# Will this change to a Trainium2 kernel pass its check?

The kernel runs 4 model parts in a row (falcon, t5enc, olmo, t5dec) on the 8 cores of one Trainium2 chip. It is written with Tile and Bass and kept as a source tree under src/, which a build step joins into one file. The check builds it, runs it in the instruction-level simulator with the race detector on, and compares the outputs with a reference. The source before the change passes.

## The change

~~~diff
--- a/src/olmo/layer.py
+++ b/src/olmo/layer.py
@@ -25,7 +25,7 @@
     def __init__(self, program, ins, out):
         super().__init__(program, ins, out, PLAN)
         self.sc, self.pr, self.pn, self.pts, self.x2ps, self.yn = {}, {}, {}, {}, {}, {}
-        self.gu, self.fs, self.gu_fresh, self.ys = {}, {}, set(), []
+        self.w, self.gu, self.fs, self.gu_fresh, self.ys = {}, {}, {}, set(), []
     def load_tables(self):
         with self.nc.allow_non_contiguous_dma(reason="rows of 128 bytes"):
             self.stream(table_loads(self), together=True, name="olmo_tables")
@@ -43,8 +43,6 @@
     def qkv(self, x):
         self.xT, self.xown = [t.rearrange("p (k t) -> p k t", t=P) for t in x.tiles], x.own
         attention_tiles(self)
-        self.gate_up = gate_up_loads(self)
-        self.stream(self.gate_up[:GATE_UP_EARLY], in_flight=IN_FLIGHT, name="olmo_gate_up")
         self.nc.scalar.preload_act_table_set("natural_log_exp_and_others")
         q0 = self.bank(0, [P, CW], F32, "q0")
         project(self, q0, "w_q", 0)
@@ -65,6 +63,8 @@
     def attention(self, fill):
         fill(0, 7)
         qk_scales(self, 6)
+        self.gate_up = gate_up_loads(self)
+        self.stream(self.gate_up[:GATE_UP_EARLY], behind=self.ex.arrived["ssq"], name="olmo_gate_up")
         for i in range(NT):
             scale_keys(self, i)
         for i in range(NT):
--- a/src/olmo/plan.py
+++ b/src/olmo/plan.py
@@ -13,7 +13,7 @@
     "mix_all0": 32, "mix_all1": 36, "y_all0": 40, "y_all1": 44.125, "y_own0": 48.25, "y_own1": 48.78125, "ssq_all": 49.5,
     **{f"{name}{i}": 66 + 4 * i + n for n, name in enumerate(TABLES) for i in range(NT)},
     "wd0": 58, "wd1": 66, "wd2": 148, "wd3": 196,
-    "sel4": 90.78125,
+    "sel4": 202,
     "ang": 163.0625, "gq": 203.5, "gk": 204, "ga": 95, "gm": 95.5,
     "wo0": 91, "wo1": 81.75, "late": 96,
     **{f"w{name}{n}": at + 4 * j for n, at in enumerate((50, 58, 132, 140, 96, 104)) for j, name in enumerate("gu")},
@@ -25,7 +25,7 @@
 SLOTS = 7
 LATE_SLOTS = 2
 IN_FLIGHT = 4
-GATE_UP_EARLY = 4
+GATE_UP_EARLY = 2
 def name_slots(ex):
     for name in ("ssq", "mix0", "mix1", "y1"):
         ex.slot(name)
@@ -51,7 +51,7 @@
     angles = [Load(ang, by_tile(ins[m][:, :]), ang[:, j, :, :]) for j, m in enumerate(("cos", "sin"))]
     return [*gains, Load(s.tile("gm", [P, CW]), blocks), *angles]
 def qkv_loads(s):
-    s.w, loads = {}, []
+    loads = []
     for m in ("w_q", "w_k", "w_v"):
         src, s.w[m] = s.ins[m].rearrange("(r p i) n -> p r i n", p=P, i=2), {}
         for h in range(2):
--- a/src/schedule.py
+++ b/src/schedule.py
@@ -7,7 +7,7 @@
 from src.t5dec.layer import Decoder
 from src.t5enc.config import input_shard_spec as spec_t5enc
 from src.t5enc.layer import Encoder
-from src.t5enc.plan import LATE_SLOTS
+from src.t5enc.plan import FIRST_SLOTS, LATE_SLOTS
 LAYERS = {
     "falcon": (Falcon, spec_falcon),
     "t5enc": (Encoder, spec_t5enc),
@@ -50,13 +50,13 @@
             olmo.down_product(load_more=t5dec.load_more)
         with stage("olmo.final_rows"):
             x = olmo.final_rows(begin_next=t5dec.begin, load_more=t5dec.load_rest)
-    with t5dec.exchange(olmo.late_landings(), LATE_SLOTS_OLMO):
+    with t5dec.exchange([*olmo.late_landings(), *t5enc.first_landings()], LATE_SLOTS_OLMO + FIRST_SLOTS):
         with stage("olmo.late_rows"):
             olmo.late_rows(t5dec.ex)
         with stage("t5dec.self_attention"):
             t5dec.self_attention(x)
         with stage("t5dec.cross_attention"):
-            x2 = t5dec.cross_attention()
+            x2 = t5dec.cross_attention(t5enc.send_first)
         with stage("t5dec.feed_forward"):
             t5dec.feed_forward(x2)
 
--- a/src/t5dec/layer.py
+++ b/src/t5dec/layer.py
@@ -44,7 +44,8 @@
         self.stream(cross_loads(self), behind=self.ex.arrived[f"mem{OWN_TILES - 1}"], desc=BUSY, name="t5dec_cross")
         self.stream(hidden_loads(self, DOWN_AHEAD), desc=FREE, name="t5dec_up")
         self._project_self()
-    def cross_attention(self):
+    def cross_attention(self, send_first):
+        send_first(self.ex)
         self.ex.settle("shared")
         cross_attention(self)
         self.keep_warm(WARM_MIX2, 3)
--- a/src/t5dec/plan.py
+++ b/src/t5dec/plan.py
@@ -14,8 +14,9 @@
     "g_a_row": 84, "g_c_row": 84, "g_m_row": 84.5,
     "mix1_all": 0, "u1_all": 4, "mix2_all": 8, "u2_all": 12, "outg": 16, "hid_all": 74,
     "kT": 28, "hT": 40, "v": 44,
+    "co_sq": 92, "co_row": 92.5, "x2n": 93, "rsb3": 94, **{f"hid{n}": 94.25 + 0.25 * n for n in range(1, 5)}, "res": 95.5,
 }
-SHELVES = ((48, 58), (166, 172), (96, 104))
+SHELVES = ((48, 58), (166, 172))
 PLAN = Plan(PLACES, SHELVES, dict(units=(1, 0)))
 SLOTS = 3 + 4 + 1 + 5 + 4 + 1 + 2
 def landing_tiles(st):
--- a/src/t5enc/ffn.py
+++ b/src/t5enc/ffn.py
@@ -1,6 +1,6 @@
 from src.common.arena import flat
 from src.common.handover import rows_to_owners
-from src.common.hw import CW, P, tokens
+from src.common.hw import CW, ENG, N_CORES, P, tokens
 from src.common.order import let_sync_see
 from src.common.products import (
     accumulate, evacuate, gelu, onto_every, onto_halves, onto_tokens, plus, times, times_rows, transpose_blocks,
@@ -80,14 +80,20 @@
     transpose_blocks(e, turned, [out[:, m, :] for m in range(2)])
     evacuate(e, "act", rows[:].rearrange("t (q m) -> t m q", m=2), turned)
     rows_to_owners(e.ex, ("own", i), e.own_rows[:, i, :], rows[:], settle=group_of(i))
-    e.ex.to_rank0(("rows", i), rows_view(e, i), [(slice(0, CW), rows[:])], own=True, settle="rows")
 def store_out(e, i):
-    if i < HANDED:
-        e.arrive("out", i, [out_view(e, i)], hold=True)
     e.store(e.out[i * P : (i + 1) * P, :], flat(rows_view(e, i)))
-    if i == NT - 1:
-        return
-    seen = [rows_view(e, i)] + [out_view(e, i), hid_view(e, i)] * (i < HANDED)
+    if i < NT - 1:
+        let_sync_see(e, [rows_view(e, i)], one_by_one=True)
+def send_first_rows(e):
+    def store(lo, hi):
+        for i in range(HANDED):
+            dst = e.out[i * P : (i + 1) * P, :].rearrange("(r t) (b c) -> (t b) r c", r=N_CORES, b=N_CORES)
+            e.nc.sync.dma_start(dst, e.first_rows[:, :, i * CW : (i + 1) * CW])
+    pieces, engines = [(slice(0, HANDED * CW), flat(e.own_rows))], (ENG.Pool, ENG.SP)
+    e.ex.to_rank0("first", e.first_rows, pieces, store=store, own=True, settle="first", engines=engines)
+def await_out(e, i):
+    e.arrive("out", i, [out_view(e, i)], hold=True)
+    seen = [out_view(e, i), hid_view(e, i)]
     if i == 0:
         seen += [mix_view(e, n) for n in range(NT)] + [t[:] for t in (*e.xy, *e.ssq)]
     let_sync_see(e, seen, one_by_one=True)
--- a/src/t5enc/layer.py
+++ b/src/t5enc/layer.py
@@ -11,7 +11,9 @@
 from src.t5enc.config import (
     ATTENTION, DH, FEED_FORWARD, HANDED, HAND_OVER, LATE, LATE_ROWS, NF, NT, START,
 )
-from src.t5enc.ffn import down, ffn_unit, ffn_up, hand_out, send_hid, send_out, store_out
+from src.t5enc.ffn import (
+    await_out, down, ffn_unit, ffn_up, hand_out, send_first_rows, send_hid, send_out, store_out,
+)
 from src.t5enc.oproj import ffn_columns, ffn_row, ffn_stats, project_o, residual_t, send_xy
 from src.t5enc.plan import (
     O_BANK, PLAN, PT_BANKS, RINGS, SCRATCH, SLOTS, S_BANKS, ZONE, attention_tiles, bias_loads, down_loads,
@@ -79,6 +81,12 @@
     def store_late_rows(self):
         for i in range(HANDED, NT):
             store_out(self, i)
+    def first_landings(self):
+        return [self.tile("first_rows", [P, 8, HANDED * CW])]
+    def send_first(self, ex):
+        self.ex = ex
+        with self.nc.named_scope("t5enc.first_rows"):
+            send_first_rows(self)
     def _constants(self):
         nc = self.nc
         self.consts.make_late()
@@ -156,7 +164,7 @@
         def load(n):
             self.load_next[n](self.ex.arrived.get(("out", 1)))
         return {
-            "F": up, "G": unit, "Z": lambda i: send_hid(self, i), "D": dn, "W": lambda i: store_out(self, i), "L": load,
+            "F": up, "G": unit, "Z": lambda i: send_hid(self, i), "D": dn, "W": lambda i: await_out(self, i), "L": load,
             "I": load_down,
         }
 
--- a/src/t5enc/plan.py
+++ b/src/t5enc/plan.py
@@ -19,6 +19,7 @@
     "xyp0": 89, "xyp1": 89.5, "xyp2": 90, "sq0": 90.5, "sq1": 91, "sq2": 91.5,
     "w_o": 188, "v": 196, "xres": 199.0625, "own_rows": 204.5,
     **{f"hid{n}": 76 + 1.25 * n for n in range(N_SEND)}, **{f"outp{n}": 79.75 + 0.5 * n for n in range(N_OUT)},
+    "first_rows": 96,
     **{f"gu{n}": 81.75 + 0.5 * n for n in range(N_GU)}, **{f"gl{n}": 83.25 + 0.25 * n for n in range(N_GU)},
     **{f"rb2_{n}": 84 + 0.5 * n for n in range(2)}, **{f"sst{n}": 85 + 0.5 * n for n in range(2)},
 }
@@ -33,7 +34,8 @@
 SCRATCH = PT_O + N_PT * T * 2
 LATE_HID = (NT - 2, NT - 1)
 LATE_SLOTS = len(LATE_HID) + NT - HANDED + 3
-SLOTS = 3 * NT - len(LATE_HID) + len(SSQ_GROUPS) + 3 * HANDED + 3
+FIRST_SLOTS = 2
+SLOTS = 3 * NT - len(LATE_HID) + len(SSQ_GROUPS) + 2 * HANDED + 2
 def slots(landed):
     return flat(landed).rearrange("p (k t) -> p k t", t=P)
 def mix_view(e, i):
@@ -46,7 +48,7 @@
 def out_view(e, i):
     return view(e.scratch, OUT_O + 4096 * i, [8, CW])
 def rows_view(e, i):
-    return view(e.scratch, OUT_O + 4096 * (i if i >= HANDED else i + HANDED), [8, CW])
+    return view(e.scratch, OUT_O + 4096 * i, [8, CW])
 def ssq_group(i):
     return next(n for n, group in enumerate(SSQ_GROUPS) if i in group)
 def ssq_view(e, i):
~~~

## Review

This first look lists the files of the source tree, to learn where exchange and the memory plan are defined.

~~~text
$ wc -l src/*
     1 src/NAME
   206 src/build.py
    83 src/common/arena.py
    35 src/common/constants.py
   158 src/common/exchange.py
    15 src/common/handover.py
    24 src/common/hw.py
    32 src/common/norms.py
    22 src/common/order.py
   131 src/common/planner.py
    78 src/common/products.py
    75 src/common/program.py
    48 src/common/routes.py
    43 src/common/sections.py
    24 src/common/softmax.py
    52 src/common/stream.py
   115 src/falcon/attention.py
    21 src/falcon/config.py
   113 src/falcon/constants.py
    67 src/falcon/layer.py
    54 src/falcon/ln1.py
    91 src/falcon/mlp.py
    70 src/falcon/oproj.py
    32 src/falcon/output.py
    24 src/falcon/plan.py
   145 src/falcon/qkv.py
     7 src/main.py
    58 src/olmo/attention.py
    25 src/olmo/config.py
    57 src/olmo/ffn.py
    42 src/olmo/final.py
   179 src/olmo/layer.py
    46 src/olmo/oproj.py
    90 src/olmo/plan.py
    46 src/olmo/qkv.py
    61 src/schedule.py
    38 src/t5dec/config.py
    97 src/t5dec/cross_attention.py
    69 src/t5dec/ffn.py
    75 src/t5dec/layer.py
    48 src/t5dec/memory.py
    52 src/t5dec/plan.py
    42 src/t5dec/project.py
   110 src/t5dec/self_attention.py
    46 src/t5enc/attention.py
    37 src/t5enc/config.py
    93 src/t5enc/ffn.py
   161 src/t5enc/layer.py
    49 src/t5enc/oproj.py
   103 src/t5enc/plan.py
    42 src/t5enc/qkv.py
  3432 total
~~~

The list showed that exchange code lies in src/common/exchange.py with 158 lines. This look is to find how slots work.

~~~text
$ cat -n src/common/exchange.py | sed -n '1,80p'
1	from contextlib import contextmanager
2	from concourse import bass
3	from src.common.arena import flat
4	from src.common.hw import ENG, N_CORES, WHOLE_CHIP
5	from src.common.routes import arms, engines_to, mask_of
6	COLUMNS = dict(repeat="R p f -> S p R f")
7	ROWS = dict(repeat="R p f -> S (R p) f")
8	SPREAD = dict(repeat="R (i j) f -> S (R i) (j f)", sizes={"i": 16, "j": 8})
9	TO_OWNERS = dict(rearrange="R (S t) c -> S (t R) c")
10	class Group:
11	    def __init__(self, slot):
12	        self.slot, self.due, self.sources = slot, [0] * N_CORES, [[] for _ in range(N_CORES)]
13	class Exchange:
14	    def __init__(self, tc, cc, number):
15	        self.tc, self.nc, self.cc, self.number = tc, tc.nc, cc, number
16	        self._free, self._slots, self._groups, self._due = iter(cc.sems), {}, {}, {}
17	        self.arrived = {}
18	    def slot(self, name):
19	        if name not in self._slots:
20	            self._slots[name] = next(self._free)
21	        return self._slots[name]
22	    def share(self, name, other):
23	        self._slots[name] = self._slots[other]
24	    def _owe(self, name, counts):
25	        due = self._due.setdefault(name, [0] * N_CORES)
26	        for rank, count in counts:
27	            due[rank] += count
28	    def _group(self, name):
29	        if name not in self._groups:
30	            self._groups[name] = Group(self.slot(("settle", name)))
31	        return self._groups[name]
32	    def _key(self, name):
33	        return f"sent{self.number}" + ("" if name is None else f".{name}")
34	    def covered(self, inst, name=None):
35	        reason = "the arrivals cover this core's own block"
36	        self.tc.declare_no_dep(inst.ins, group=self._key(name), reason=reason)
37	        return inst
38	    def broadcast(self, name, dst, src, *, settle=None, **pattern):
39	        group = self._group(settle) if settle else None
40	        count = self.cc.remote_dma_broadcast_einops(
41	            dst, src, remote_sem=self.slot(name), local_sem=group and group.slot, **pattern
42	        )
43	        self._owe(name, [(rank, count) for rank in range(N_CORES)])
44	        for rank in range(N_CORES) if group else ():
45	            group.due[rank] += self.nc.gpsimd.remote_dma_broadcast_local_sem_inc
46	            group.sources[rank].append(src)
47	        for key in (self._key(None), self._key(name)):
48	            self.tc.add_to_no_dep_group(key, self.cc.last_trigger.ins)
49	    def gather(self, name, dst, src, *, settle=None, **pattern):
50	        self.broadcast(name, dst, src, settle=settle, **pattern)
51	        self.arrive(name, [dst])
52	    def _post(self, arm, name, moves, group):
53	        to = [[(*arm.to(rank, engines), dst) for rank, dst in dsts] for engines, _, dsts in moves]
54	        local = group and group.slot
55	        if len(moves) == 1 and len(to[0]) == 1:
56	            (engines, src, _), [[(pnc, rid, dst)]] = moves[0], to
57	            return self.cc.remote_dma(
58	                dst, src, remote_sem=self.slot(name), local_sem=local, pid=pnc, routing_id=rid,
59	                dma_engine_mask=mask_of(engines),
60	            )
61	        return self.cc.remote_dma_fused(
62	            [
63	                bass.RemoteDMATransfer(
64	                    dma_engine_mask=mask_of(engines), srcs=[src],
65	                    dsts=[bass.Dst(dst, rid=rid, pnc=pnc, write_sem=self.slot(name).sem) for pnc, rid, dst in dsts],
66	                )
67	                for (engines, src, _), dsts in zip(moves, to)
68	            ],
69	            local_sem=local,
70	        )
71	    def send(self, name, plan, *, settle=None, apart=False):
72	        group = self._group(settle) if settle else None
73	        plans = [plan(rank) for rank in range(N_CORES)]
74	        for rank, moves in enumerate(plans):
75	            used = [e for lane, _, _ in moves for e in lane]
76	            assert len(used) == len({*used}), (rank, used)
77	            for lane, src, dsts in moves:
78	                self._owe(name, [(to, len(lane)) for to, _ in dsts])
79	                if group:
80	                    group.due[rank] += len(lane)
~~~

The file list gave exchange.py 158 lines, so its second half is needed with the first. This look is to find the rest of the exchange: who sends, who waits and what settle clears.

~~~text
$ cat -n src/common/exchange.py | sed -n '81,158p'
81	                    group.sources[rank].append(src)
82	        for arm in arms(self.tc):
83	            if plans[arm.rank]:
84	                sent = self._post(arm, name, plans[arm.rank], group)
85	                if apart:
86	                    self.tc.declare_no_dep(sent.ins, group=self._key(None), reason="it shares no bytes with them")
87	    def deliver(self, name, plan, tiles, **how):
88	        self.send(name, plan, **how)
89	        self.arrive(name, tiles)
90	    @property
91	    def last_send(self):
92	        return self.cc.last_trigger
93	    def arrive(self, name, tiles, *, rank=None, hold=False):
94	        due = self._due[name]
95	        if rank is None:
96	            assert len({*due}) == 1 and due[0], (name, due)
97	        count = due[rank or 0]
98	        marker = self.cc.wait_inc(self.slot(name), count, acquire=[t[:] for t in tiles], block_collective=hold)
99	        if rank is None:
100	            del self._due[name]
101	        self.arrived[name] = marker
102	        return marker
103	    def settle(self, name):
104	        group = self._groups[name]
105	        due, sources = group.due, group.sources
106	        group.due, group.sources = [0] * N_CORES, [[] for _ in range(N_CORES)]
107	        if len({*due}) == 1:
108	            every = []
109	            for ap in (ap for one in sources for ap in one):
110	                if not any(ap is one for one in every):
111	                    every.append(ap)
112	            if due[0]:
113	                self.cc.wait_inc(group.slot, due[0], acquire_for_writing=every, block_collective=True)
114	            return
115	        for arm in arms(self.tc):
116	            if due[arm.rank]:
117	                self.cc.wait_inc(
118	                    group.slot, due[arm.rank], acquire_for_writing=sources[arm.rank], block_collective=True
119	                )
120	    def to_rank0(
121	        self, name, tile, pieces, cuts=((0, N_CORES),), *, store=None, own=False, lanes=None, settle=None,
122	        engines=(ENG.Pool,), last=True,
123	    ):
124	        slot_of = {rank: (name, n) for n, (lo, hi) in enumerate(cuts) for rank in range(lo, hi)}
125	        lanes = lanes or [engines_to(rank, 0) for rank in range(N_CORES)]
126	        group = self._group(settle) if settle else None
127	        senders = range(0 if own else 1, N_CORES)
128	        for rank in senders:
129	            self._owe(slot_of[rank], [(0, len(pieces) * len(lanes[rank]))])
130	            for _, src in pieces if group else ():
131	                group.due[rank] += len(lanes[rank])
132	                group.sources[rank].append(src)
133	        for arm in arms(self.tc, engines):
134	            for cols, src in pieces if arm.rank in senders else ():
135	                move = (lanes[arm.rank], src, [(0, tile[:, arm.rank, cols])])
136	                self._post(arm, slot_of[arm.rank], [move], group)
137	            for n, (lo, hi) in enumerate(cuts) if arm.rank == 0 and last else ():
138	                if any(self._due.get((name, n), ())):
139	                    self.arrive((name, n), [tile[:, lo:hi, :]], rank=0)
140	                if store:
141	                    store(lo, hi)
142	        for n in range(len(cuts)) if last else ():
143	            self._due.pop((name, n), None)
144	    def close(self):
145	        for name in self._groups:
146	            self.settle(name)
147	        assert not self._due, f"never awaited: {self._due}"
148	        assert next(self._free, None) is None, "more slots than names"
149	@contextmanager
150	def opened(program, slots, landings):
151	    tc = program.tc
152	    program.blocks += 1
153	    with tc.collective(replica_groups=WHOLE_CHIP, sems=slots, shared_outs=[t[:] for t in landings]) as cc:
154	        ex = Exchange(tc, cc, program.blocks)
155	        yield ex
156	        ex.close()
157	def gather_slots(ex, name, dst, src, settle=None):
158	    ex.gather(name, flat(dst), flat(src), settle=settle, **SPREAD)
~~~

exchange.py line 148 demands that names use all slots, so counts matter. This look is to find in which block the T5 encoder opens its exchange and how the schedule orders late rows.

~~~text
$ cat -n src/schedule.py | sed -n '1,61p'
1	from src.falcon.config import input_shard_spec as spec_falcon
2	from src.falcon.layer import Falcon
3	from src.olmo.config import input_shard_spec as spec_olmo
4	from src.olmo.layer import Olmo
5	from src.olmo.plan import LATE_SLOTS as LATE_SLOTS_OLMO
6	from src.t5dec.config import input_shard_spec as spec_t5dec
7	from src.t5dec.layer import Decoder
8	from src.t5enc.config import input_shard_spec as spec_t5enc
9	from src.t5enc.layer import Encoder
10	from src.t5enc.plan import LATE_SLOTS
11	LAYERS = {
12	    "falcon": (Falcon, spec_falcon),
13	    "t5enc": (Encoder, spec_t5enc),
14	    "olmo": (Olmo, spec_olmo),
15	    "t5dec": (Decoder, spec_t5dec),
16	}
17	def shard_spec():
18	    return {f"{name}_{k}": v for name, (_, spec) in LAYERS.items() for k, v in spec().items()}
19	def make_layers(program, ins, outs):
20	    for (name, (layer, _)), out in zip(LAYERS.items(), outs):
21	        yield layer(program, {k.removeprefix(name + "_"): v for k, v in ins.items() if k.startswith(name + "_")}, out)
22	def run(program, ins, outs):
23	    falcon, t5enc, olmo, t5dec = make_layers(program, ins, outs)
24	    stage = program.nc.named_scope
25	    with falcon.exchange_up():
26	        falcon.attention_and_up()
27	    t5enc.load_first()
28	    with falcon.exchange_down():
29	        x = falcon.down()
30	    with stage("t5enc.start"):
31	        t5enc.start(x)
32	    olmo.load_tables()
33	    with t5enc.exchange():
34	        with stage("t5enc.attention"):
35	            t5enc.attention()
36	        with stage("t5enc.feed_forward"):
37	            x = t5enc.feed_forward(*olmo.early())
38	    with olmo.exchange(t5enc.late_landings(), LATE_SLOTS):
39	        with stage("t5enc.late"):
40	            t5enc.late(olmo.ex)
41	        with stage("olmo.qkv"):
42	            olmo.qkv(x)
43	        with stage("olmo.attention"):
44	            olmo.attention(t5enc.late_rows)
45	        with stage("olmo.output_projection"):
46	            olmo.output_projection(t5enc.late_rows)
47	        with stage("olmo.hidden"):
48	            olmo.hidden(store_late=t5enc.store_late_rows, load_next=t5dec.load_first)
49	        with stage("olmo.down_product"):
50	            olmo.down_product(load_more=t5dec.load_more)
51	        with stage("olmo.final_rows"):
52	            x = olmo.final_rows(begin_next=t5dec.begin, load_more=t5dec.load_rest)
53	    with t5dec.exchange(olmo.late_landings(), LATE_SLOTS_OLMO):
54	        with stage("olmo.late_rows"):
55	            olmo.late_rows(t5dec.ex)
56	        with stage("t5dec.self_attention"):
57	            t5dec.self_attention(x)
58	        with stage("t5dec.cross_attention"):
59	            x2 = t5dec.cross_attention()
60	        with stage("t5dec.feed_forward"):
61	            t5dec.feed_forward(x2)
~~~

first_rows takes 96 onward. This look is to find what else olmo places at 96, with tile shapes and the landings.

~~~text
$ cat -n src/olmo/plan.py | sed -n '1,80p'
1	from concourse import bass
2	from src.common.arena import Plan, flat, view
3	from src.common.constants import mark, zero_one
4	from src.common.hw import ALU, CW, D, F32, KD, N_CORES, P
5	from src.common.stream import Load, by_tile, on_all, weight
6	from src.olmo.config import F, FT, H, NT, T, YW
7	TABLES = ("ca_q", "sa_q", "ca_k", "sa_k")
8	PLACES = {
9	    "w_q0": 20, "w_q1": 24, "w_k0": 28, "w_k1": 188, "w_v0": 192, "w_v1": 196,
10	    "prob0": 20, "prob1": 21, "qh0": 23, "kh0": 23.5, "qh1": 24, "kh1": 24.5,
11	    "x2T": 20, **{f"hT{m}": 28 + m / 2 for m in range(FT)}, "yn0": 188, "yn1": 192,
12	    **{f"part{i}_{n}": 188 + 4 * i + n for i in range(NT) for n in range(4)},
13	    "mix_all0": 32, "mix_all1": 36, "y_all0": 40, "y_all1": 44.125, "y_own0": 48.25, "y_own1": 48.78125, "ssq_all": 49.5,
14	    **{f"{name}{i}": 66 + 4 * i + n for n, name in enumerate(TABLES) for i in range(NT)},
15	    "wd0": 58, "wd1": 66, "wd2": 148, "wd3": 196,
16	    "sel4": 90.78125,
17	    "ang": 163.0625, "gq": 203.5, "gk": 204, "ga": 95, "gm": 95.5,
18	    "wo0": 91, "wo1": 81.75, "late": 96,
19	    **{f"w{name}{n}": at + 4 * j for n, at in enumerate((50, 58, 132, 140, 96, 104)) for j, name in enumerate("gu")},
20	    "wg6": 116, "wu6": 156,
21	}
22	SHELVES = ((0, 20), (74, 76))
23	PLAN = Plan(PLACES, SHELVES)
24	BEHIND = {"y0": "ssq", "part0": "mix0", "part1": "mix1", "x": "ssq"}
25	SLOTS = 7
26	LATE_SLOTS = 2
27	IN_FLIGHT = 4
28	GATE_UP_EARLY = 4
29	def name_slots(ex):
30	    for name in ("ssq", "mix0", "mix1", "y1"):
31	        ex.slot(name)
32	    for name, before in BEHIND.items():
33	        ex.share(name, before)
34	def landing_tiles(s):
35	    s.lands(s.tile("ssq_all", [4 * N_CORES, P], F32))
36	    s.mix_all = s.lands(*s.numbered("mix_all", NT, [P, N_CORES, H, P]))
37	    s.y_all = s.lands(*s.numbered("y_all", NT, [P, N_CORES, YW], F32))
38	    s.y_own = s.lands(*s.numbered("y_own", NT, [P, YW], F32))
39	    s.part_all0 = view(flat(s.y_all[0]), 0, [N_CORES, CW])
40	    s.part_all1 = [view(flat(s.y_all[1]), 1024 * n, [512]) for n in range(4)]
41	    s.x_next, s.rows1 = flat(s.mix_all[0]), flat(s.mix_all[1], keep=2)
42	def attention_tiles(s):
43	    s.make(dict(stat=[4], rsc=[4]), F32)
44	    s.make(dict(qT=[H, T], kT=[H, T]))
45	    s.v, s.sm = s.numbered("v", NT, [P, CW]), s.numbered("sm", NT, [P, 8], F32)
46	    s.qr, s.kr = s.numbered("qr", NT, [P, CW], F32), s.numbered("kr", NT, [P, CW], F32)
47	def table_loads(s):
48	    ins, ang = s.ins, s.tile("ang", [P, 2, NT, 64])
49	    gains = [on_all(s.tile(name, [P, CW]), ins[m][:]) for name, m in (("gq", "g_qn"), ("gk", "g_kn"), ("ga", "g_a2"))]
50	    blocks = bass.AP(ins["g_m2"], 0, [[0, P // N_CORES], [CW, N_CORES], [1, CW]])
51	    angles = [Load(ang, by_tile(ins[m][:, :]), ang[:, j, :, :]) for j, m in enumerate(("cos", "sin"))]
52	    return [*gains, Load(s.tile("gm", [P, CW]), blocks), *angles]
53	def qkv_loads(s):
54	    s.w, loads = {}, []
55	    for m in ("w_q", "w_k", "w_v"):
56	        src, s.w[m] = s.ins[m].rearrange("(r p i) n -> p r i n", p=P, i=2), {}
57	        for h in range(2):
58	            t = s.tile(f"{m}{h}", [P, 4, 2, CW])
59	            loads.append(Load(t, src[:, 4 * h : 4 * h + 4, :, :]))
60	            s.w[m] |= {8 * h + 2 * r + i: t[:, r, i, :] for r in range(4) for i in range(2)}
61	    return loads
62	def o_loads(s):
63	    return [weight(s, f"wo{n}", [P, KD // 2, CW], "w_o", by_tile, cut) for n, cut in enumerate((slice(0, 8), slice(8, 16)))]
64	def gate_up_loads(s):
65	    s.wgu, s.wgu_tile, loads = {}, {}, []
66	    views = [s.ins[m].rearrange("(r p i) n -> p r i n", p=P, i=2) for m in ("w_gate", "w_up")]
67	    cuts = (0, 1, 2, 3, 4, 5, 6, 8)
68	    for lo, hi in zip(cuts, cuts[1:]):
69	        for j in range(2):
70	            t = s.tile(f"w{'gu'[j]}{lo}", [P, hi - lo, 2, F])
71	            loads.append(Load(t, views[j][:, lo:hi, :, :]))
72	            for r in range(lo, hi):
73	                s.wgu[j, r], s.wgu_tile[j, r] = t[:, r - lo, :, :], t
74	    return loads
75	def down_loads(s):
76	    s.wd = s.numbered("wd", 4, [P, 2, D])
77	    src = by_tile(s.ins["w_down"][:, :])
78	    return [Load(s.wd[q], src[:, 2 * q : 2 * q + 2, :]) for q in range(4)]
79	def make_matrices(s):
80	    each = [dict(base=-4 * r, pattern=[[-1, 4]], step=1) for r in range(N_CORES)]
~~~

Hazards named so far: bytes at 96 shared by first_rows and olmo's late tile, slot counts and moved loads. This look is to find the order in olmo/layer.py.

~~~text
$ cat -n src/olmo/layer.py | sed -n '1,80p'
1	from contextlib import contextmanager
2	from src.common.exchange import TO_OWNERS
3	from src.common.handover import Handed, rows_to_all
4	from src.common.hw import CW, F32, KD, P
5	from src.common.products import evacuate, keep_warm_in
6	from src.common.program import Layer
7	from src.olmo.attention import (
8	    exponents, heads_T, mix_heads, normalize, open_scores, probs_T, qk_scales, row_max, scale_keys, scale_queries,
9	    scores,
10	)
11	from src.olmo.config import NT, T
12	from src.olmo.ffn import down, down_late_last, finish_hidden, gate_up, gate_up_open
13	from src.olmo.final import (
14	    add_partials, fold_partials, norm_and_add, own_rows, rows_to_rank0, send_partials, square_rows,
15	)
16	from src.olmo.oproj import o_project, x_part, y_norm, y_parts
17	from src.olmo.plan import (
18	    GATE_UP_EARLY, IN_FLIGHT, PLAN, SLOTS, attention_tiles, down_loads, gate_up_loads, landing_tiles,
19	    make_late_matrices, make_matrices, name_slots, o_loads, qkv_loads, table_loads,
20	)
21	from src.olmo.qkv import (
22	    negated_sines, project, project_rotate, rope_tables, rotate, send_statistics, sum_squares,
23	)
24	class Olmo(Layer):
25	    def __init__(self, program, ins, out):
26	        super().__init__(program, ins, out, PLAN)
27	        self.sc, self.pr, self.pn, self.pts, self.x2ps, self.yn = {}, {}, {}, {}, {}, {}
28	        self.gu, self.fs, self.gu_fresh, self.ys = {}, {}, set(), []
29	    def load_tables(self):
30	        with self.nc.allow_non_contiguous_dma(reason="rows of 128 bytes"):
31	            self.stream(table_loads(self), together=True, name="olmo_tables")
32	    def early(self):
33	        def attention(behind):
34	            self.stream(qkv_loads(self), behind=behind, name="olmo_qkv")
35	        return attention, lambda _: make_matrices(self), lambda _: self.stream(o_loads(self), name="olmo_o")
36	    @contextmanager
37	    def exchange(self, also, slots):
38	        landing_tiles(self)
39	        self.lands(*also)
40	        with self.block(SLOTS + slots):
41	            name_slots(self.ex)
42	            yield
43	    def qkv(self, x):
44	        self.xT, self.xown = [t.rearrange("p (k t) -> p k t", t=P) for t in x.tiles], x.own
45	        attention_tiles(self)
46	        self.gate_up = gate_up_loads(self)
47	        self.stream(self.gate_up[:GATE_UP_EARLY], in_flight=IN_FLIGHT, name="olmo_gate_up")
48	        self.nc.scalar.preload_act_table_set("natural_log_exp_and_others")
49	        q0 = self.bank(0, [P, CW], F32, "q0")
50	        project(self, q0, "w_q", 0)
51	        negated_sines(self)
52	        v = self.vps = [self.bank(4 + i, [P, CW], F32, f"v{i}") for i in range(NT)]
53	        sum_squares(self, q0, 0, 0)
54	        for i in range(NT):
55	            rope_tables(self, i, "q", self.gq[:])
56	            rope_tables(self, i, "k", self.gk[:])
57	        rotate(self, q0, "q", 0, self.qr[0])
58	        project_rotate(self, 1, 0, 2)
59	        project_rotate(self, 0, 1, 1)
60	        project_rotate(self, 1, 1, 3)
61	        project(self, v[0], "w_v", 0, range(0, 4))
62	        send_statistics(self, 6)
63	        project(self, v[0], "w_v", 0, range(4, KD))
64	        evacuate(self, "act", self.v[0][:], v[0][:])
65	    def attention(self, fill):
66	        fill(0, 7)
67	        qk_scales(self, 6)
68	        for i in range(NT):
69	            scale_keys(self, i)
70	        for i in range(NT):
71	            scale_queries(self, i)
72	        open_scores(self, 0, (2, 3))
73	        project(self, self.vps[1], "w_v", 1, range(0, 5))
74	        heads_T(self, self.kh0, self.kT, 0, 0, "dve")
75	        heads_T(self, self.qh0, self.qT, 0, 1, "act")
76	        heads_T(self, self.kh1, self.kT, 1, 4, "dve")
77	        heads_T(self, self.qh1, self.qT, 1, 7, "act")
78	        scores(self, 0)
79	        open_scores(self, 1, (6, 0))
80	        scores(self, 1)
~~~

This look is to find the next lines of olmo/layer.py.

~~~text
$ cat -n src/olmo/layer.py | sed -n '81,160p'
81	        row_max(self, 0, 0)
82	        row_max(self, 0, 1)
83	        exponents(self, 0, 0)
84	        exponents(self, 0, 1)
85	        row_max(self, 1, 0)
86	        project(self, self.vps[1], "w_v", 1, range(5, 11))
87	        self.keep_warm(1, 1)
88	        normalize(self, 0, 0)
89	        normalize(self, 0, 1)
90	        exponents(self, 1, 0)
91	        row_max(self, 1, 1)
92	        exponents(self, 1, 1)
93	        probs_T(self, 0, (4, 1))
94	        mix_heads(self, 0, (2, 3))
95	        project(self, self.vps[1], "w_v", 1, range(11, KD))
96	        evacuate(self, "act", self.v[1][:], self.vps[1][:])
97	        self.tile("x2T", [P, KD, T])
98	        self.keep_warm(1, 0)
99	        normalize(self, 1, 0)
100	        normalize(self, 1, 1)
101	        probs_T(self, 1, (4, 5))
102	        mix_heads(self, 1, (6, 7))
103	        make_late_matrices(self)
104	    def output_projection(self, fill):
105	        x_part(self, 0, (0, 1))
106	        fill(1, 6)
107	        fill(2, 7)
108	        o_project(self, 0, (4, 5))
109	        o_project(self, 1, (4, 5))
110	        x_part(self, 1, (6, 7))
111	        fill(3, 5)
112	        fill(4, 5)
113	        loads = [*self.gate_up[GATE_UP_EARLY:], *down_loads(self)]
114	        self.stream(loads, behind=self.ex.arrived["y0"], in_flight=IN_FLIGHT, name="olmo_down")
115	        keep_warm_in(self, self.x2ps[1, 0][:], 3)
116	    def hidden(self, store_late, load_next):
117	        y_norm(self, 0)
118	        y_parts(self, 0, (2, 3))
119	        store_late()
120	        early, late = range(0, 4), range(4, 8)
121	        gate_up_open(self, early)
122	        gate_up(self, early, range(0, 2), slice(0, P))
123	        y_norm(self, 1)
124	        y_parts(self, 1, (4, 5))
125	        gate_up(self, early, range(0, 2), slice(P, T))
126	        gate_up_open(self, late)
127	        gate_up(self, late, range(0, 2))
128	        gate_up(self, range(0, 8), range(2, 14))
129	        load_next()
130	        self.nc.scalar.preload_act_table_set("silu_and_others")
131	        finish_hidden(self, range(14, KD))
132	        for i in range(NT):
133	            self.ex.broadcast("yown", self.y_own[i][:], self.ys[i][:], settle="part", **TO_OWNERS)
134	        self.ex.arrive("yown", self.y_own, hold=True)
135	    def down_product(self, load_more):
136	        self.nc.scalar.preload_act_table_set("natural_log_exp_and_others")
137	        self.tile("late", [P, 4, CW], F32)
138	        self.part = [self.tiles([f"part{i}_{n}" for n in range(4)], [P, 512]) for i in range(NT)]
139	        down_late_last(self, 0, (0, 1, 2), (0, 1, 2))
140	        for n in range(4):
141	            if n == 3:
142	                down(self, 0, n, (n,))
143	            send_partials(self, 0, n, "part0")
144	        load_more(self.ex.last_send)
145	        self.ex.arrive("part0", [self.part_all0])
146	        down(self, 1, 0, (5,))
147	        send_partials(self, 1, 0, "part1")
148	        own_rows(self, 4)
149	        down(self, 1, 1, (6,))
150	        send_partials(self, 1, 1, "part1")
151	        down(self, 1, 2, (7, 2))
152	        send_partials(self, 1, 2, "part1")
153	        self.ex.arrive("part1", self.part_all1[:3])
154	        for part in range(2):
155	            down(self, 1, 3, (5, 3), part)
156	            send_partials(self, 1, 3, "part13", slice(part * CW, (part + 1) * CW))
157	        self.ex.arrive("part13", self.part_all1[3:])
158	    def final_rows(self, begin_next, load_more):
159	        begin_next(0)
160	        y0 = self.bank(2, [P, CW], F32, "y0")
~~~

The changed decoder plan drops the shelf from 96 to 104 and gives fixed places from 92 to 96. This look is to find the other places of decoder tiles, to see whether they overlap.

~~~text
$ cat -n src/t5dec/plan.py | sed -n '1,52p'
1	from src.common.arena import Plan
2	from src.common.hw import CW, D, F32, KD, N_CORES, P
3	from src.common.stream import Load, as_row, weight
4	from src.t5dec.config import FL, HALF, KF, OWN_TILES, RT, S, T
5	PLACES = {
6	    "wq": 104, "wk": 112, "wv": 120, "wck": 128,
7	    "wg0": 104, "wu0": 109, "wg1": 114, "wu1": 119, **{f"cs_p{n}": 124 + 2 * n for n in range(4)},
8	    "cs_pT0": 132, "cs_pT1": 134,
9	    "wcv": 20, "wo": 87, "wcq": 58, "wco": 66, "wd4": 87, "wd5": 89.5, "cs_pT2": 60, "cs_pT3": 62,
10	    **{f"memT{n}": 172 + 4 * n for n in range(RT)}, "wd6": 172, "wd7": 174.5,
11	    **{f"{name}{n}": 177.5 + 0.5 * (3 * n + i) for n in range(5) for i, name in enumerate(("gs", "gl", "us"))},
12	    **{f"mem{n}": 136 + 4 * n for n in range(OWN_TILES)}, "wg2": 136, "wu2": 141, "wg3": 146, "wu3": 151,
13	    **{f"wd{n}": 156 + 2.5 * n for n in range(4)},
14	    "g_a_row": 84, "g_c_row": 84, "g_m_row": 84.5,
15	    "mix1_all": 0, "u1_all": 4, "mix2_all": 8, "u2_all": 12, "outg": 16, "hid_all": 74,
16	    "kT": 28, "hT": 40, "v": 44,
17	}
18	SHELVES = ((48, 58), (166, 172), (96, 104))
19	PLAN = Plan(PLACES, SHELVES, dict(units=(1, 0)))
20	SLOTS = 3 + 4 + 1 + 5 + 4 + 1 + 2
21	def landing_tiles(st):
22	    slots = [KD, T]
23	    st.make(dict(mix1_all=slots, u1_all=slots, u2_all=slots, mix2_all=[2, KD, HALF], hid_all=[KF, T]))
24	    st.tiles(("rows1", "rows2"), [N_CORES, T], F32)
25	    st.arriving = st.lands(st.mix1_all, st.u1_all, st.u2_all, st.mix2_all, st.hid_all, st.rows1, st.rows2)
26	    st.lands(*st.memT[OWN_TILES:], st.tile("outg", [P, N_CORES, CW]))
27	def attention_tiles(st):
28	    st.memT = st.numbered("memT", RT, [P, KD, P])
29	    st.make(dict(xs=[CW], kT=[2, S], v=[RT, CW]))
30	def row(st, name, n):
31	    return [as_row(st.tile(f"{name}_row", [1, n]), st.ins[name][:])]
32	def square(st, name):
33	    return [weight(st, name, [P, KD, CW], name[0] + "_" + name[1:])]
34	def memory(st, n):
35	    return [Load(st.tile(f"mem{n}", [P, D]), st.ins["mem"][P * n : P * n + P, :])]
36	def gate_up(st, n):
37	    cut = slice(4 * n, 4 * n + 4)
38	    parts = (("wg", "w_gate"), ("wu", "w_up"))
39	    return [weight(st, f"{t}{n}", [P, 4, FL], src, cut=cut) for t, src in parts]
40	def down(st, parts):
41	    return [weight(st, f"wd{n}", [P, 5, CW], "w_down", cut=slice(5 * n, 5 * n + 5)) for n in parts]
42	def first_loads(st):
43	    return row(st, "g_a", D) + memory(st, 0) + square(st, "wck") + memory(st, 1)
44	def projection_loads(st):
45	    return square(st, "wq") + square(st, "wk")
46	def more_loads(st):
47	    loads = square(st, "wv") + memory(st, 2) + row(st, "g_c", CW) + row(st, "g_m", CW) + square(st, "wcv")
48	    return loads + memory(st, 3) + square(st, "wo")
49	def cross_loads(st):
50	    return square(st, "wcq") + gate_up(st, 0) + gate_up(st, 1)
51	def hidden_loads(st, down_ahead):
52	    return square(st, "wco") + gate_up(st, 2) + gate_up(st, 3) + down(st, down_ahead)
~~~

olmo/layer.py line 137 puts the late tile at 96, where first_rows is also to land. This look is to find what late_landings and late_rows of olmo do with it.

~~~text
$ cat -n src/olmo/layer.py | sed -n '158,179p'
158	    def final_rows(self, begin_next, load_more):
159	        begin_next(0)
160	        y0 = self.bank(2, [P, CW], F32, "y0")
161	        add_partials(self, y0)
162	        square_rows(self, y0[:], 0)
163	        rows0 = self.tile("rows0", [P, CW])
164	        norm_and_add(self, 0, 0, rows0[:])
165	        rows_to_all(self.ex, "x", self.x_next, rows0[:])
166	        load_more(self.ex.last_send)
167	        self.ex.settle("part")
168	        self.store(self.out[0:P, :], self.x_next)
169	        begin_next(1)
170	        fo = self.bank(3, [P, CW], F32, "fo")
171	        fold_partials(self, fo)
172	        square_rows(self, fo[:], 1)
173	        norm_and_add(self, 1, 4, self.rows1[:, 0, :])
174	        return Handed([self.x_next], arrival=self.ex.arrived["x"])
175	    def late_landings(self):
176	        return [self.rows1]
177	    def late_rows(self, ex):
178	        self.ex = ex
179	        rows_to_rank0(self)
~~~

olmo's final code reads or writes late, x_next and rows1. This look is to find in final.py who writes the late tile, and when the last read of it comes.

~~~text
$ cat -n src/olmo/final.py | sed -n '1,42p'
1	from src.common.arena import view
2	from src.common.hw import CW, D, ENG, F32, N_CORES, P
3	from src.common.norms import inv_sqrt_on_act, square_sums
4	from src.common.products import scaled_plus, times
5	from src.olmo.config import EPS, NT, TOK, YC, YW
6	def send_partials(s, i, n, name, cols=slice(0, 512)):
7	    part = s.part[i][n][:, cols]
8	    if i:
9	        s.ex.broadcast(name, s.part_all1[n][:, cols], part, settle="part", rearrange="R (S t) f -> S (R t) f")
10	        return
11	    for b in (2 * n, 2 * n + 1):
12	        block = part[:, (b - 2 * n) * CW : (b - 2 * n + 1) * CW]
13	        s.ex.broadcast(name, s.part_all0[b::8, :, :], block, settle="part", rearrange="R (S t) c -> S t R c")
14	def add_partials(s, ps):
15	    s.products(ps[:], ((s.consts.ident[:], s.part_all0[:, r, :]) for r in range(N_CORES)))
16	def fold_partials(s, ps):
17	    blocks = lambda b: s.part_all1[b // 2][:, b % 2 * CW : (b % 2 + 1) * CW]
18	    s.products(ps[:], ((s.fold[:, 8 - b : 8 - b + P], blocks(b)) for b in range(8)))
19	def own_rows(s, bank):
20	    ps, ss = s.bank(bank, [P, NT], F32, "oss"), s.tile("oss", [P, NT], F32)
21	    for i in range(NT):
22	        pairs = ((s.blk[:], s.y_own[i][:, c : c + 1]) for c in range(YC, YW))
23	        s.products(ps[:, i : i + 1], pairs, first=i == 0, last=i == NT - 1)
24	    inv_sqrt_on_act(s, ss[:], ps[:], 1.0 / D, EPS)
25	    for i in range(NT):
26	        scaled_plus(s, s.late[:, i, :], view(s.y_own[i], 0, [CW]), ss[:, i : i + 1], s.xown[:, i, :])
27	def square_rows(s, y, i):
28	    st = s.fs[i] = s.tile(f"fs{i}", [P, 2], F32)
29	    square_sums(s, st[:, 0:1], y, s.tile("junk", [P, CW])[:])
30	    times(s, s.late[:, 2 + i, :], y, s.gm[:])
31	def norm_and_add(s, i, bank, out):
32	    st, tot = s.fs[i], s.bank(bank, [P, 1], F32, "ft")
33	    s.products(tot[:], [(s.blk[:], st[:, 0:1])])
34	    inv_sqrt_on_act(s, st[:, 1:2], tot[:], 1.0 / D, EPS)
35	    scaled_plus(s, out, s.late[:, 2 + i, :], st[:, 1:2], s.late[:, i, :])
36	def rows_to_rank0(s):
37	    def store(lo, hi):
38	        at = P + lo * TOK
39	        dst = s.out[at : at + (hi - lo) * TOK, :].rearrange("(r t) (b c) -> (t b) r c", t=TOK, b=8)
40	        s.nc.sync.dma_start(dst, s.rows1[:, lo:hi, :])
41	    pieces, cuts = [(slice(0, CW), s.rows1[:, 0, :])], ((0, 1), (1, 4), (4, 8))
42	    s.ex.to_rank0("rows", s.rows1, pieces, cuts, store=store, engines=(ENG.Pool, ENG.SP))
~~~

The out arrival loses its rows companion, and W steps now call await_out. This look is to find in t5enc/config.py which steps use W, and the values of HANDED, NT and NF.

~~~text
$ cat -n src/t5enc/config.py | sed -n '1,37p'
1	from src.common.hw import ALL8, N_CORES, P
2	T, FF = 768, 5120
3	NT = T // P
4	HEADS, DH = 4, 64
5	FC = FF // N_CORES
6	NF = FC // P
7	EPS = 1e-6
8	NB = 2 * T - 1
9	STRIP = T + (NT - 1) * P
10	HANDED = 2
11	def input_shard_spec():
12	    return {
13	        "w_q": (None, ALL8),
14	        "w_k": (None, ALL8),
15	        "w_v": (None, ALL8),
16	        "pos_bias": (ALL8, None),
17	        "w_o": (None, ALL8),
18	        "g_m": (ALL8,),
19	        "w_gate": (None, ALL8),
20	        "w_up": (None, ALL8),
21	        "w_down": (None, ALL8),
22	    }
23	START = """
24	    T0 U0 T1 U1 T2 K0 K1 R0 E0 R1 U2 E1 T3 K2 R2 E2 U3 T4 K3 R3 U4 E3 T5 K4 R4 K5 E4 U5 R5 E5 Q0 V0
25	"""
26	ATTENTION = """
27	    S0 Q2 S1 Q1 P0 V5 S2 V1 P1 V4 S3 V3 P2 S4 V2 P3 S5 A0 Q3 A1 N0 P4 M0 A2 P5 S6 Q4 S7 A3 N1
28	    Q5 P6 M1 S8 A4 Y0 P7 A5 S9 N2 O0 P8 A6 X0 S10 H1 A7 M2 N3 P9 S11 O1
29	"""
30	HAND_OVER = """
31	    A8 M3 A9 N4 P10 Y3 P11 X1 M4 A10 A11 F0.0 N5 O2 O3 M5
32	"""
33	FEED_FORWARD = """
34	    F0.1 X2 F0.2 F0.3 X3 O4 O5 X4 F0.4 X5 I0 Z0 G1 Z1 G2 Z2 L1 G3 Z3 D0 D1 W0 W1 L0 G4
35	"""
36	LATE = "Z4 G5 Z5 D2 L2"
37	LATE_ROWS = ((4, 0, 256), (5, 0, 128), (3, 0, 128), (5, 128, 256), (3, 128, 256))
~~~

How does stream use behind without in_flight?

~~~text
$ grep -rnE '"ssq"|xres|def qk_scales|behind|in_flight|ex\.gather|s\.w\b|st\.tile\(|\bs\.tile\(f?"(stat|sc)|layer\.tile\(' src
src/common/handover.py:9:    ex.gather(name, dst, src, settle=settle, **COLUMNS)
src/common/handover.py:11:    ex.gather(name, dst, src, **SPREAD)
src/common/handover.py:13:    ex.gather(name, dst, src, settle=settle, **TO_OWNERS)
src/common/stream.py:14:    return Load(layer.tile(name, shape), whole if cut is None else whole[:, cut, :])
src/common/stream.py:34:    def __call__(self, loads, *, behind=None, in_flight=SEMS, desc=None, together=False, name="loads"):
src/common/stream.py:44:                if n >= in_flight and not together:
src/common/stream.py:45:                    queue.wait_ge(*turns[n - in_flight])
src/common/stream.py:48:        if behind is not None:
src/common/stream.py:49:            hold_back(self.tc, section, behind, "leave the DMA engines to the exchange")
src/common/order.py:6:def hold_back(tc, inst, behind, reason):
src/common/order.py:7:    tc.add_manual_dep(inst, behind.ins.name, SYNC, reason=reason)
src/common/exchange.py:158:    ex.gather(name, flat(dst), flat(src), settle=settle, **SPREAD)
src/common/norms.py:30:    layer.ex.gather(name, landing[:], row[:], settle=settle, **ROWS)
src/t5dec/self_attention.py:14:    evacuate(st, "dve", st.tile(name, shape, F32)[:], ps[:])
src/t5dec/self_attention.py:16:    ssq = st.tile("ssq1", [P, 1], F32)
src/t5dec/self_attention.py:21:    transpose_gained(st, banks, st.tile("hT", [P, KD, T]), st.x, st.g_a)
src/t5dec/self_attention.py:23:    rs, scale = (st.tile(name, [P, 1], F32) for name in ("rs1", "scale1"))
src/t5dec/self_attention.py:28:    column_to_rows(st, ps[:], [st.rs1[:]], st.consts.identf[:], st.tile("rsb1", [P, T], F32)[:])
src/t5dec/self_attention.py:31:    st.transpose(ps, st.tile("xsT", [P, 2, T]), [cols[:, m, :] for m in range(2)])
src/t5dec/self_attention.py:35:    out = st.tile(name, [P, 2, T])
src/t5dec/self_attention.py:45:    evacuate(st, "act", st.tile("vs", [P, CW])[:], ps[:], gain=st.rs1[:])
src/t5dec/self_attention.py:49:    rinv, rb = st.tile("ss_rinv", [P, HL], F32), st.tile("ss_rb", [P, HL, 32], F32)
src/t5dec/self_attention.py:54:    rq = st.tile("ss_rq", [P, T], F32)
src/t5dec/self_attention.py:68:    nm, bias, sums = (st.tile(name, [P, HL], F32) for name in ("ss_nm", "ss_bias", "ss_sum"))
src/t5dec/self_attention.py:69:    prob, scale = st.tile("ss_p", [P, HL, P]), st.scale1[:]
src/t5dec/self_attention.py:84:    pT = st.tile("ss_pT", [P, HL, T])
src/t5dec/self_attention.py:94:    mix = st.tile("ss_mix", [P, 2, T])
src/t5dec/layer.py:24:    def load_more(self, behind):
src/t5dec/layer.py:25:        self.stream(projection_loads(self), behind=behind, desc=BUSY, name="t5dec_qkv")
src/t5dec/layer.py:26:    def load_rest(self, behind):
src/t5dec/layer.py:27:        self.stream(more_loads(self), behind=behind, desc=BUSY, name="t5dec_more")
src/t5dec/layer.py:44:        self.stream(cross_loads(self), behind=self.ex.arrived[f"mem{OWN_TILES - 1}"], desc=BUSY, name="t5dec_cross")
src/t5dec/layer.py:52:        self.stream(down(self, DOWN_BEHIND), behind=copied, desc=FREE, name="t5dec_down")
src/t5dec/project.py:6:    out = st.tile(name, [P, 2, T], F32)
src/t5dec/project.py:13:    xT = st.tile(f"{name}_x", [P, 2, T], F32)
src/t5dec/project.py:14:    u, sq = st.tile(f"{name}_u", [P, 2, T]), st.tile(f"{name}_sq", [P, 2, T])
src/t5dec/project.py:28:    send_sums(st, to, ps, st.tile(f"{name}_row", [1, T], F32), rows)
src/t5dec/project.py:32:    rs, ms = st.tile(name, [T, 1], F32), st.tile(f"{name}_ms", [T, 1], F32)
src/t5dec/project.py:36:    xn = st.tile("x2n", [P, 2 * P], F32)
src/t5dec/plan.py:26:    st.lands(*st.memT[OWN_TILES:], st.tile("outg", [P, N_CORES, CW]))
(76 lines in all)
~~~

The cut list did show stream.py lines 44, 45, 48 and 49, where in_flight waits and one section held back as a whole are used. Does wd0 at 58 in the same stream as wg1 at 58 and wu1 at 62 form a cycle?

## Verdict

1. The change alters gate-up loading, first rows and decoder places.
2. first_rows at 96 overlaps late, whose last read (final.py 35) is emitted before the decoder exchange opens; the shelf 96..104 is dropped.
3. Two new slots match ("first", 0) and its settle group; the encoder loses two rows names and one group.
4. The risk that weighs most: olmo/plan.py 15 and 19 put wd0 at 58 and wg1, wu1 at 58 and 62. With GATE_UP_EARLY 4, wg1 and wu1 came in the earlier stream, so the stream of layer.py 113-114 could wait for their readers.
5. With 2, wg1, wu1 and wd0 are loads of one stream, likely one section (stream.py 44-49). wd0 needs wg1 and wu1 freed, freed by gate_up in hidden, which needs that section. The section then likely waits on itself.
6. How Tile acquires tiles within a section was not read, so this is weighed, not proved: deadlock.

Forecast: deadlock.

## The check

~~~text
tile_stack_falcon_t5_olmo_t5dec_b.py: 49 modules, 3294 lines
E   concourse.bass_interp.DeadlockException: Deadlock detected!
E   Tile wd0_18563 (needed by I-24591, InstRemoteWaitInc from src/common/stream.py:40) is waiting for a slot of tag 'offset=59392 bytes=8192 bufs=1 align_bytes=32' of pool 'arena' (bufs=1); live tiles on the bytes of that tag's free slots: wg1_17030, wu1_17031.
E   If tiles on the same bytes must be live at the same time, give one of them other bytes, for example with offset= or a larger ring window.
Core 0 deadlocked waiting for tile slot wd0_18563 (space=SB, bytes=1048576, tag=Some("offset=59392 bytes=8192 bufs=1 align_bytes=32_arena_95")) in I-24591
(cores stuck: [0]; every core's waits and its program are in check.log)
1 failed
~~~

## Finding the cause

The review's question is answered yes: wd0 waits at line 40 of src/common/stream.py for wg1 and wu1, which are live. This look is to find whether one section takes all tiles of a stream, and on which queue and semaphores it runs.

~~~text
$ cat -n src/common/stream.py | sed -n '1,52p'
1	from src.common.hw import P
2	from src.common.order import hold_back
3	SEMS = 16
4	BUSY, FREE = 2048, 8192
5	class Load:
6	    def __init__(self, tile, src, out=None, queue="sync"):
7	        self.tile, self.src, self.out, self.queue = tile, src, tile[:] if out is None else out, queue
8	def by_partition(src):
9	    return src.rearrange("(p k) n -> p k n", p=P)
10	def by_tile(src):
11	    return src.rearrange("(k p) n -> p k n", p=P)
12	def weight(layer, name, shape, src, rows=by_partition, cut=None):
13	    whole = rows(layer.ins[src][:, :])
14	    return Load(layer.tile(name, shape), whole if cut is None else whole[:, cut, :])
15	def as_row(tile, src):
16	    return Load(tile, src.rearrange("(o c) -> o c", o=1))
17	def on_all(tile, src):
18	    return Load(tile, src.unsqueeze(0).broadcast_to((P, src.shape[0])))
19	class Section:
20	    def __init__(self, ins):
21	        self.ins = ins
22	class Stream:
23	    def __init__(self, tc):
24	        self.tc, self.nc, self.turn = tc, tc.nc, 0
25	        self.sems, self.seen = [tc.alloc_semaphore(f"stream{n}") for n in range(SEMS)], {}
26	    def _turns(self, loads, together):
27	        turns, count = [], {}
28	        for n in range(len(loads)):
29	            sem = self.sems[(self.turn + (0 if together else n)) % SEMS]
30	            count[sem.name] = count.get(sem.name, 0) + 16
31	            turns.append((sem, count[sem.name]))
32	        self.turn += 1 if together else len(loads)
33	        return [turns[-1]] * len(loads) if together else turns
34	    def __call__(self, loads, *, behind=None, in_flight=SEMS, desc=None, together=False, name="loads"):
35	        turns, done = self._turns(loads, together), {}
36	        for load, turn in zip(loads, turns):
37	            tile = load.tile.tensor.name
38	            assert self.seen.setdefault(tile, loads) is loads, f"{tile} is in two lists: its parts would load in turn"
39	            done.setdefault(turn, []).append(load.tile)
40	        with self.tc.tile_critical(done=done, name=name):
41	            section = self.tc.active_crit_inst
42	            for n, (load, (sem, _)) in enumerate(zip(loads, turns)):
43	                queue = getattr(self.nc, load.queue)
44	                if n >= in_flight and not together:
45	                    queue.wait_ge(*turns[n - in_flight])
46	                how = {} if desc is None else {"max_dma_last_dim": desc}
47	                queue.dma_start(out=load.out, in_=load.src, **how).then_inc(sem, 16)
48	        if behind is not None:
49	            hold_back(self.tc, section, behind, "leave the DMA engines to the exchange")
50	        return Section(section)
51	    def plain(self, queue, dst, src):
52	        return getattr(self.nc, queue).dma_start(dst, src)
~~~

The message names I-24591 of stream.py line 40, and the live tiles wg1_17030 and wu1_17031. This look is to find which instructions in check.log wait for that section or for those tiles.

~~~text
$ grep -rnE 'I-24591|wg1_17030|wu1_17031|wd0_18563' check.log
6:Core 0, ins I-24592, InstRemoteWaitInc from src/common/stream.py:40 deadlocked waiting for instruction I-24591, InstRemoteWaitInc from src/common/stream.py:40 to start in instruction I-24592
10:Core 0, ins I-24595, InstNoOp from src/common/stream.py:40 deadlocked waiting for instruction I-24591, InstRemoteWaitInc from src/common/stream.py:40 to start in instruction I-24595
14:Core 0, ins I-18568, BassTileCriticalSection from src/common/stream.py:40 deadlocked waiting for instruction I-24591, InstRemoteWaitInc from src/common/stream.py:40 to start in instruction I-18568
41:Core 0, ins I-18609, InstRemoteWaitInc from src/common/stream.py:40 deadlocked waiting for instruction I-24591, InstRemoteWaitInc from src/common/stream.py:40 to complete in instruction I-18609
5223:Core 0, ins I-24655, InstRemoteWaitInc from src/common/stream.py:40 deadlocked waiting for instruction I-24591, InstRemoteWaitInc from src/common/stream.py:40 to start in instruction I-24655
5254:Core 0, ins I-21586, InstRemoteWaitInc from src/common/stream.py:40 deadlocked waiting for instruction I-24591, InstRemoteWaitInc from src/common/stream.py:40 to start in instruction I-21586
15104:Core 0, ins I-23890, BassTilePoolBoundary (release boundary of pool arena) from src/common/program.py:19 deadlocked waiting for instruction I-24591, InstRemoteWaitInc from src/common/stream.py:40 to complete in instruction I-23890
26324:Core 0 deadlocked waiting for tile slot wd0_18563 (space=SB, bytes=1048576, tag=Some("offset=59392 bytes=8192 bufs=1 align_bytes=32_arena_95")) in instruction I-24591
43608:I-18569:  SP DMACopy out=[sym_ap(wg1_17030)] in=[sym_ap(olmo_w_gate)] queue=qSPDynamicHW mode=Copy oob_is_err=True cce_op=AluOpType.bypass single_packet=False ant_dge_precooked=True  update:S[stream15]+=16 layer=timed_kernel/olmo.output_projection
43609:I-18570:  SP DMACopy no_sync_deps=[I-18569] out=[sym_ap(wu1_17031)] in=[sym_ap(olmo_w_up)] queue=qSPDynamicHW mode=Copy oob_is_err=True cce_op=AluOpType.bypass single_packet=False ant_dge_precooked=True  update:S[stream0]+=16 layer=timed_kernel/olmo.output_projection
43629:I-18590:  SP DMACopy no_sync_deps=[I-18589] out=[sym_ap(wd0_18563)] in=[sym_ap(olmo_w_down)] queue=qSPDynamicHW mode=Copy oob_is_err=True cce_op=AluOpType.bypass single_packet=False ant_dge_precooked=True  update:S[stream11]+=16 layer=timed_kernel/olmo.output_projection
50426:E   Tile wd0_18563 (needed by I-24591, InstRemoteWaitInc from src/common/stream.py:40) is waiting for a slot of tag 'offset=59392 bytes=8192 bufs=1 align_bytes=32' of pool 'arena' (bufs=1); live tiles on the bytes of that tag's free slots: wg1_17030, wu1_17031.
~~~

wg1 and wu1 must be freed by readers in olmo's gate-up products. This look is to find in olmo/ffn.py the order in which gate_up, gate_up_open and finish_hidden read the weights.

~~~text
$ cat -n src/olmo/ffn.py | sed -n '1,57p'
1	from src.common.hw import ACTF, F32, KD, P, tokens
2	from src.common.products import evacuate, times
3	from src.common.sections import GATED, Steps, gated_section
4	from src.olmo.config import FT, T
5	def gate_up_open(s, ms):
6	    for m in ms:
7	        s.gu[m] = s.bank(m, [P, 2, T], F32, f"gu{m}")
8	        s.gu_fresh.add(m)
9	def gate_up_pair(s, m, j, k, cols=slice(0, T)):
10	    return s.wgu[j, k // 2][:, k % 2, tokens(m)], s.x2T[:, k, cols]
11	def gate_up(s, ms, ks, cols=slice(0, T)):
12	    for k in ks:
13	        for m in ms:
14	            for j in range(2):
15	                pair = [gate_up_pair(s, m, j, k, cols)]
16	                s.products(s.gu[m][:, j, cols], pair, first=m in s.gu_fresh, last=k == KD - 1, skip_group_check=True)
17	                s.gu_fresh.discard(m)
18	def finish_hidden(s, ks):
19	    nc, steps = s.nc, Steps(s.tc, "gate_up", [step for step in GATED if step != "scaled"])
20	    s.hT, sg = s.numbered("hT", FT, [P, T]), s.numbered("sg", 2, [P, T], F32)
21	    weights = list({id(s.wgu_tile[j, k // 2]): s.wgu_tile[j, k // 2] for k in ks for j in range(2)}.values())
22	    done = {steps.at("products", FT): [*weights, s.x2T], steps.at("gated", FT): []}
23	    done |= {steps.at("multiplied", m + 1): [s.hT[m], s.gu[m]] for m in range(FT)}
24	    done[steps.at("multiplied", FT)] += sg
25	    def products(m):
26	        for k in ks:
27	            for j in range(2):
28	                pair = [gate_up_pair(s, m, j, k)]
29	                last = s.products(s.gu[m][:, j, :], pair, first=False, last=k == KD - 1, skip_group_check=True)
30	        return last
31	    gated_section(
32	        s, steps, FT, done, products=products,
33	        gate=lambda m: nc.scalar.activation(sg[m % 2][:], s.gu[m][:, 0, :], ACTF.Silu),
34	        multiply=lambda m: times(s, s.hT[m][:], s.gu[m][:, 1, :], sg[m % 2][:]),
35	        buffers=2,
36	        last=lambda: steps.wait(nc.gpsimd, "products", 1),
37	    )
38	def down(s, i, n, banks, part=None):
39	    w = 512 // len(banks)
40	    for c in range(len(banks)) if part is None else (part,):
41	        ps = s.bank(banks[c], [P, w], F32, "dn")
42	        down_sum(s, ps, i, n * 512 + c * w, range(FT))
43	        down_copy(s, ps, i, n, c)
44	def down_sum(s, ps, i, lo, ks):
45	    w = lambda k: s.wd[k // 2][:, k % 2, lo : lo + ps.shape[1]]
46	    pairs = ((s.hT[k][:, tokens(i)], w(k)) for k in ks)
47	    s.products(ps[:], pairs, first=ks[0] == 0, last=ks[-1] == FT - 1)
48	def down_copy(s, ps, i, n, c=0):
49	    w = ps.shape[1]
50	    evacuate(s, "dve" if (n + c) % 2 else "act", s.part[i][n][:, c * w : (c + 1) * w], ps[:])
51	def down_late_last(s, i, ns, banks):
52	    ps = {n: s.bank(b, [P, 512], F32, "dn") for n, b in zip(ns, banks)}
53	    for ks in (range(0, 4), range(4, 6), range(6, FT)):
54	        for n in ns:
55	            down_sum(s, ps[n], i, n * 512, ks)
56	            if ks[-1] == FT - 1:
57	                down_copy(s, ps[n], i, n)
~~~

stream.py lines 40 to 50 make one critical section per stream, and check.log shows that wd0 must get its bytes before section I-18568 starts, while the same section loads wg1 and wu1. In ffn.py lines 12 to 16 the products take k in order, so r=1 needs its own weights. Does a section apart for the down weights cure the cycle?

The message names wd0 (at offset 59392 bytes, 58 KB) waiting for the live wg1 and wu1, at 58 and 62 in olmo/plan.py. stream.py lines 40 to 47 put all loads of a stream into one critical section; check.log shows section I-18568 waiting for I-24591, the taking of wd0, to start. The DMACopies I-18569 and I-18570 inside that section load wg1 and wu1, which are freed after gate_up in hidden has read them, so the section waits for readers of its own loads. With GATE_UP_EARLY at 4, wg1 and wu1 were in the earlier stream. The change to 2 moved them to lines 113 to 114 of olmo/layer.py, into the stream that also loads wd0. The cure loads the down weights in a stream of their own after the gate-up rest.

~~~diff
--- a/src/olmo/layer.py
+++ b/src/olmo/layer.py
@@ -110,8 +110,9 @@
         x_part(self, 1, (6, 7))
         fill(3, 5)
         fill(4, 5)
-        loads = [*self.gate_up[GATE_UP_EARLY:], *down_loads(self)]
-        self.stream(loads, behind=self.ex.arrived["y0"], in_flight=IN_FLIGHT, name="olmo_down")
+        rest = self.gate_up[GATE_UP_EARLY:]
+        self.stream(rest, behind=self.ex.arrived["y0"], in_flight=IN_FLIGHT, name="olmo_gate_up_rest")
+        self.stream(down_loads(self), in_flight=IN_FLIGHT, name="olmo_down")
         keep_warm_in(self, self.x2ps[1, 0][:], 3)
     def hidden(self, store_late, load_next):
         y_norm(self, 0)
~~~

The build likely gets past wd0, since its section can start once gate_up has read wg1 and wu1 from the section before it. The check then likely passes on all 8 cores; a second fault from sel4, first_rows or the decoder places remains possible, because no run has reached them yet.

~~~text
tile_stack_falcon_t5_olmo_t5dec_b.py: 49 modules, 3295 lines
Relative error of output 0 in the simulator: 4.741e-03
Relative error of output 1 in the simulator: 6.352e-03
Relative error of output 2 in the simulator: 7.200e-03
Relative error of output 3 in the simulator: 8.167e-03
1 passed
~~~

## Why

With GATE_UP_EARLY lowered from 4 to 2, the stream in output_projection of src/olmo/layer.py loaded wg1, wu1 and wd0 together. src/olmo/plan.py places wd0 at 58, over wg1 at 58 and wu1 at 62, and src/common/stream.py puts one stream's loads into one critical section. check.log shows that section, I-18568, waiting for I-24591 to start, which waits for the bytes of wd0 while wg1 and wu1 are live; their reads follow in hidden. The build stopped there. With the four down loads in a stream of their own and the rest of the change in place, the check passed. That patch also dropped the y0 dependency of the down loads, which no run tried apart. In these runs, wd0 in one stream with wg1 and wu1 failed, and wd0 in a later stream than theirs held.

Read before the verdict: src/common/exchange.py:1-80, src/common/exchange.py:81-158, src/schedule.py:1-61, src/olmo/plan.py:1-80, src/olmo/layer.py:1-80, src/olmo/layer.py:81-160, src/t5dec/plan.py:1-52, src/olmo/layer.py:158-179, src/olmo/final.py:1-42, src/t5enc/config.py:1-37.
